# Will this change to a Trainium2 kernel pass its check?

The kernel runs 3 model parts in a row (mamba780, stable3, mt5d) on the 8 cores of one Trainium2 chip. It is written with Tile and Bass and kept as a source tree under src/, which a build step joins into one file. The check builds it, runs it in the instruction-level simulator with the race detector on, and compares the outputs with a reference. The source before the change passes.

## The change

~~~diff
--- a/src/common/stream.py
+++ b/src/common/stream.py
@@ -43,6 +43,8 @@
                     sync.wait_ge(sem, seen[sem.num])
                 seen[sem.num] = seen.get(sem.num, 0) + 16
                 sync.dma_start(out=dst, in_=src, max_dma_last_dim=LONGEST).then_inc(sem, 16)
+    def yielding(self):
+        self.depth = SHALLOW
     def hold(self, tile):
         sync = self.core.nc.sync
         sync.keepalive_nop([sync.lower_ap(tile[:])])
--- a/src/mamba780/outproj.py
+++ b/src/mamba780/outproj.py
@@ -40,7 +40,7 @@
         self.exchange.send(y[:])
         return y0
     def store(self):
-        pool, y0 = self.core.nc.gpsimd, self.y0
-        pool.dma_start(out=self.core.outs[0][:, :], in_=y0[:, : c.D])
-        pool.tensor_copy(y0[:, c.D :], y0[:, : c.TWICE])
+        nc, y0 = self.core.nc, self.y0
+        nc.sync.dma_start(out=self.core.outs[0][:, :], in_=y0[:, : c.D])
+        nc.gpsimd.tensor_copy(y0[:, c.D :], y0[:, : c.TWICE])
 
--- a/src/mt5d/layer.py
+++ b/src/mt5d/layer.py
@@ -1,14 +1,18 @@
 from src.common.exchange import Exchange
 from src.common.types import BF, CORES, F32, P
+from src.common.warm import Warmer
 from src.mt5d import attention, mlp, norm, output
 from src.mt5d import config as c
 from src.mt5d.blocks import SLOTS
 def cross_half(core, w, x, keys, values, heads):
     columns = norm.Columns(core, w, x, 1, 7, "t_hc")
     queries = attention.Queries(core, columns.gained, w.w["cq"], SLOTS, 1, "t_cqps")
+    warm = Warmer(core, 0, "cross")
+    warm.run(4, 128)
     queries.run(3)
     root = columns.root()
     heads.place(lambda: queries.run(SLOTS.count - 3), root)
+    warm.run(4, 128)
     def scores(g, i):
         cols = slice(i * c.PIECE, (i + 1) * c.PIECE)
         return [(heads.block(g, s), keys[:, SLOTS.per_group * g + s, cols]) for s in range(SLOTS.per_group)]
@@ -27,18 +31,17 @@
     core.nc.gpsimd.memset(hidden[:, n:], 0.0)
     rows = core.arena.over("t_wqkv", [c.T, CORES, c.COLS], BF, name="t_everyy")
     by_sender = hidden[:, :n].rearrange("p (r f) -> p r f", r=CORES)
-    exchange = Exchange(core, every_h[:], every_r[:], every_x[:], by_sender, rows[:], far.buffer()[:])
+    exchange = Exchange(core, every_h[:], every_r[:], every_x[:], by_sender, far.buffer()[:], rows[:])
     columns = norm.Columns(core, w, x, 2, 1, "t_hm")
     exchange.send(columns.gained[:].rearrange("p j q -> p (j q)"))
     exchange.send(columns.root()[:])
     exchange.send(x[:].rearrange("p j q -> p (j q)"))
-    hid = mlp.hidden(core, w, every_h, every_r)
-    exchange.send(hid[:].rearrange("p m t -> p (m t)"))
+    far.part()
+    exchange.send(mlp.hidden(core, w, every_h, every_r)[:].rearrange("p m t -> p (m t)"))
     residual = output.residual(core, w, every_x)
     far.part()
+    exchange.send(far.own()[:])
     exchange.send(mlp.down(core, w, hidden, residual)[:])
-    far.part()
-    exchange.send(far.own()[:])
     core.nc.sync.dma_start(out=core.outs[2][:, :], in_=rows[:].rearrange("t r f -> t (r f)"))
     far.store()
 
--- a/src/mt5d/memory.py
+++ b/src/mt5d/memory.py
@@ -1,5 +1,5 @@
 from src.common.matmul import chain
-from src.common.transpose import transpose_blocks
+from src.common.transpose import transpose
 from src.common.types import BF, P
 from src.mt5d import config as c
 def transposed(core, w):
@@ -7,7 +7,8 @@
     out = w.region.tile([P, c.KD, c.MEM], BF, name="t_memt")
     for m in range(c.MB):
         ps = core.arena.bank(2 + m % 2, [P, c.KD, P], BF, name=f"t_memps{m}")
-        transpose_blocks(core, ps, w.mem[:, m, :], range(c.KD))
+        for j in range(c.KD):
+            transpose(core, ps[:, j, :], w.mem[:, m, j :: c.KD])
         (nc.vector.tensor_copy if m % 2 else nc.scalar.copy)(out[:, :, m * P : (m + 1) * P], ps[:])
     return out
 def keys(core, w, memt):
--- a/src/mt5d/plan.py
+++ b/src/mt5d/plan.py
@@ -31,7 +31,7 @@
         load = self.core.stream.load
         for n in ("ck", "cv"):
             w = self.w[n] = self.region.tile([P, c.KD, c.SLOT], BF, name="t_w" + n)
-            load(w, (w[:], stream.rows_by_block(self._dram(n), P)))
+            load(w, (w[:].rearrange("p j c -> p (j c)"), self._dram(n).rearrange("(p j) c -> p (j c)", p=P)))
     def load_o(self, half):
         if half == 0:
             self.o = stream.Pieces(self.core, self.region, c.KD, c.KD // 2, c.D, "t_wo")
--- a/src/schedule.py
+++ b/src/schedule.py
@@ -1,5 +1,4 @@
 from src.common.consts import Consts
-from src.common.stream import SHALLOW
 from src.common.warm import Warmer
 from src.handover import Handover
 from src.mamba780 import layer as mamba
@@ -81,7 +80,7 @@
     mix.pairs(0, 8, 4, cached)
     sc.chunk()
     cached.load_last()
-    stream.depth = SHALLOW
+    stream.yielding()
     out.load_near()
     sm.row_parts(2, sc.out)
     mix.pairs(8, 8, 6, cached)
@@ -98,7 +97,6 @@
     t.load_memory_weights()
     t.load_o(0)
     t.load_o(1)
-    t.load_cq()
     mix.group_total(2)
     mix.begin(new, new_token.v)
     mix.fold(0, 24)
@@ -112,22 +110,24 @@
     mixes = handover.mixes(mix.finish(40, 48))
     mask = mt5_self.causal(core, t)
     h_self, h_cross = Heads(core, t, PAIRS, "t_qself"), Heads(core, t, SLOTS, "t_qcross")
-    Warmer(core, 7, "mixes").run(12)
+    Warmer(core, 7, "mixes").run(20)
     x2 = handover.near(out, y0)
     memt = mt5_memory.transposed(core, t)
     far = oproj.Far(core, s, mixes, out, y0, x2)
+    stream.hold(x2)
+    t.load_cq()
+    out.load_far()
     h, root, x0 = mt5_norm.first(core, t, x2)
     rows = handover.qkv(mt5_self.project(core, t, h, root))
     handover.source(mt5_memory.keys(core, t, memt), mt5_memory.values(core, t, memt))
     stream.hold(handover.keys)
     t.load_co()
-    out.load_far()
     t.load_gate_up()
     t.load_down()
+    m_out.store()
+    far.store_near()
     Warmer(core, 7, "qkv").run(6)
     xs = mt5_self.run(core, t, rows, x0, mask, h_self)
     xc = mt5.cross_half(core, t, xs, handover.keys, handover.values, h_cross)
-    m_out.store()
-    far.store_near()
     mt5.mlp_half(core, t, xc, far)
 
--- a/src/stable3/oproj.py
+++ b/src/stable3/oproj.py
@@ -34,7 +34,7 @@
         self.every = self.w.late.tile([c.B, CORES, c.FAR], BF, name="s_rest")
         return self.every
     def store_near(self):
-        self.core.nc.gpsimd.dma_start(out=self.core.outs[1][:, : c.X2], in_=self.x2[:].rearrange("p r f -> p (r f)"))
+        self.core.nc.sync.dma_start(out=self.core.outs[1][:, : c.X2], in_=self.x2[:].rearrange("p r f -> p (r f)"))
     def store(self):
         self.core.nc.sync.dma_start(out=self.core.outs[1][:, c.X2 :], in_=self.every[:].rearrange("p r f -> p (r f)"))
 
~~~

## Review

The change moves stores to the sync queue, swaps Exchange arguments in src/mt5d/layer.py and re-lays memory weights. Which files make up src/?

~~~text
$ wc -l src/*
    1 src/NAME
  206 src/build.py
   47 src/common/arena.py
   35 src/common/consts.py
   15 src/common/core.py
   25 src/common/exchange.py
    9 src/common/matmul.py
   15 src/common/norms.py
   20 src/common/softmax.py
   61 src/common/stream.py
    8 src/common/transpose.py
    9 src/common/types.py
   13 src/common/vectors.py
   14 src/common/warm.py
   37 src/handover.py
   36 src/main.py
   17 src/mamba780/config.py
   28 src/mamba780/conv.py
   39 src/mamba780/decay.py
   43 src/mamba780/inproj.py
   40 src/mamba780/layer.py
   48 src/mamba780/mix.py
   45 src/mamba780/outproj.py
   40 src/mamba780/plan.py
   31 src/mamba780/vectors.py
   61 src/mt5d/attention.py
   76 src/mt5d/blocks.py
   20 src/mt5d/config.py
   43 src/mt5d/layer.py
   27 src/mt5d/memory.py
   27 src/mt5d/mlp.py
   35 src/mt5d/norm.py
   13 src/mt5d/output.py
   57 src/mt5d/plan.py
   40 src/mt5d/selfattn.py
  132 src/schedule.py
   27 src/stable3/config.py
   54 src/stable3/fold.py
   43 src/stable3/keys.py
   31 src/stable3/norm.py
   39 src/stable3/oproj.py
  100 src/stable3/plan.py
   48 src/stable3/qkv.py
   50 src/stable3/scores.py
   47 src/stable3/softmax.py
   28 src/stable3/tables.py
   57 src/stable3/values.py
 1937 total
~~~

The listing placed the exchange in src/common/exchange.py, 25 lines, whose constructor arguments are swapped by the change. What do the last two constructor arguments mean?

~~~text
$ cat -n src/common/exchange.py | sed -n '1,25p'
1	from src.common.types import CORES
2	GROUP = [list(range(CORES))]
3	TO_ALL = "R p f -> S p R f"
4	BY_RECEIVER = "R p (S f) -> S p R f"
5	class Exchange:
6	    def __init__(self, core, *outs, stream=None):
7	        self.outs = outs
8	        self.scope = core.tc.collective(replica_groups=GROUP, shared_outs=list(outs), sems=len(outs), stream=stream)
9	        self.cc = self.scope.__enter__()
10	        self.sent = 0
11	    def send(self, *sources, patterns=None, alone=False):
12	        cc, first = self.cc, self.sent
13	        self.sent += len(sources)
14	        outs, sems = self.outs[first : self.sent], cc.sems[first : self.sent]
15	        patterns = patterns or [TO_ALL] * len(sources)
16	        incs = []
17	        for dst, src, sem, pattern in zip(outs, sources, sems, patterns):
18	            form = {"rearrange" if pattern == BY_RECEIVER else "repeat": pattern}
19	            incs.append(cc.remote_dma_broadcast_einops(dst, src, remote_sem=sem, **form))
20	        for dst, sem, inc in zip(outs, sems, incs):
21	            cc.wait_inc(sem, inc, acquire=[dst], block_collective=alone)
22	        if self.sent == len(self.outs):
23	            self.scope.__exit__(None, None, None)
24	def gather(core, dst, src, pattern=TO_ALL, stream=None):
25	    Exchange(core, dst, stream=stream).send(src, patterns=[pattern])
~~~

The listing placed the mt5d layer in src/mt5d/layer.py, 43 lines. In which order does mlp_half send, and which buffers does it pass?

~~~text
$ cat -n src/mt5d/layer.py | sed -n '1,43p'
1	from src.common.exchange import Exchange
2	from src.common.types import BF, CORES, F32, P
3	from src.mt5d import attention, mlp, norm, output
4	from src.mt5d import config as c
5	from src.mt5d.blocks import SLOTS
6	def cross_half(core, w, x, keys, values, heads):
7	    columns = norm.Columns(core, w, x, 1, 7, "t_hc")
8	    queries = attention.Queries(core, columns.gained, w.w["cq"], SLOTS, 1, "t_cqps")
9	    queries.run(3)
10	    root = columns.root()
11	    heads.place(lambda: queries.run(SLOTS.count - 3), root)
12	    def scores(g, i):
13	        cols = slice(i * c.PIECE, (i + 1) * c.PIECE)
14	        return [(heads.block(g, s), keys[:, SLOTS.per_group * g + s, cols]) for s in range(SLOTS.per_group)]
15	    def value(i, b):
16	        first = b * c.MB * c.SLOT + i * c.SLOT
17	        return values[:, first : first + P]
18	    mixed = attention.Attention(core, w, heads, c.MB, P, ((3, 5), 1, 7, 0), "t_ca").run(scores, value)
19	    weight = lambda j, m: w.w["co"][:, j * c.D + m * P : j * c.D + (m + 1) * P]
20	    return attention.add_projection(core, w, x, mixed, weight, SLOTS, 3, "t_x2")
21	def mlp_half(core, w, x, far):
22	    t, n = w.acts.tile, CORES * c.HB * c.T
23	    every_h = t([P, CORES, c.KD * c.MINE], BF, name="t_everyh")
24	    every_r = t([P, CORES, c.MINE], F32, name="t_everyr")
25	    every_x = t([P, CORES, c.KD * c.MINE], F32, name="t_everyx")
26	    hidden = t([P, n + c.PAD], BF, name="t_everyhid")
27	    core.nc.gpsimd.memset(hidden[:, n:], 0.0)
28	    rows = core.arena.over("t_wqkv", [c.T, CORES, c.COLS], BF, name="t_everyy")
29	    by_sender = hidden[:, :n].rearrange("p (r f) -> p r f", r=CORES)
30	    exchange = Exchange(core, every_h[:], every_r[:], every_x[:], by_sender, rows[:], far.buffer()[:])
31	    columns = norm.Columns(core, w, x, 2, 1, "t_hm")
32	    exchange.send(columns.gained[:].rearrange("p j q -> p (j q)"))
33	    exchange.send(columns.root()[:])
34	    exchange.send(x[:].rearrange("p j q -> p (j q)"))
35	    hid = mlp.hidden(core, w, every_h, every_r)
36	    exchange.send(hid[:].rearrange("p m t -> p (m t)"))
37	    residual = output.residual(core, w, every_x)
38	    far.part()
39	    exchange.send(mlp.down(core, w, hidden, residual)[:])
40	    far.part()
41	    exchange.send(far.own()[:])
42	    core.nc.sync.dma_start(out=core.outs[2][:, :], in_=rows[:].rearrange("t r f -> t (r f)"))
43	    far.store()
~~~

The listing placed the stable3 output projection in src/stable3/oproj.py, 39 lines. What do part, own, buffer and store do there?

~~~text
$ cat -n src/stable3/oproj.py | sed -n '1,39p'
1	from concourse import bass
2	from src.common.matmul import chain
3	from src.common.types import BF, CORES, P
4	from src.stable3 import config as c
5	def residual(core, x, first, width):
6	    return core.consts.shift[:], x[:, bass.ds(core.pid * width + first, width)]
7	def head(every, h):
8	    first = h // c.HEADS * c.HEADS * c.B + h % c.HEADS
9	    return every[:, first : first + c.HEADS * (P - 1) + 1 : c.HEADS]
10	def near(core, w, every, out, x):
11	    ps = core.arena.bank(5, [P, c.NEAR], name="s_nearps")
12	    pairs = [residual(core, x, 0, c.NEAR)]
13	    chain(core.nc, ps[:], pairs + [(head(every, h), out.near[:, h, :]) for h in range(c.D // c.E)])
14	    own = w.late.tile([c.B, c.NEAR], BF, name="s_ynear")
15	    core.nc.vector.tensor_copy(own[:], ps[: c.B, :])
16	    return own
17	class Far:
18	    def __init__(self, core, w, every, out, x, x2):
19	        self.core, self.w, self.mixes, self.out, self.x, self.x2 = core, w, every, out, x, x2
20	        self.done, self.heads = 0, c.D // c.E
21	    def part(self):
22	        if self.done == 0:
23	            self.ps = self.core.arena.bank(0, [P, c.FAR], name="s_farps")
24	            lhsT, rhs = residual(self.core, self.x, c.X2, c.FAR)
25	            self.core.nc.tensor.matmul(self.ps[:], lhsT=lhsT, rhs=rhs, start=True, stop=False)
26	        for h in range(self.done, self.done + self.heads // 2):
27	            self.core.nc.tensor.matmul(self.ps[:], lhsT=head(self.mixes, h), rhs=self.out.far[h * 2 // self.heads][:, h % (self.heads // 2), :], start=False, stop=h == self.heads - 1)
28	        self.done += self.heads // 2
29	    def own(self):
30	        own = self.w.late.tile([c.B, c.FAR], BF, name="s_yfar")
31	        self.core.nc.vector.tensor_copy(own[:], self.ps[: c.B, :])
32	        return own
33	    def buffer(self):
34	        self.every = self.w.late.tile([c.B, CORES, c.FAR], BF, name="s_rest")
35	        return self.every
36	    def store_near(self):
37	        self.core.nc.gpsimd.dma_start(out=self.core.outs[1][:, : c.X2], in_=self.x2[:].rearrange("p r f -> p (r f)"))
38	    def store(self):
39	        self.core.nc.sync.dma_start(out=self.core.outs[1][:, c.X2 :], in_=self.every[:].rearrange("p r f -> p (r f)"))
~~~

Exchange pairs outs with sends by order, and the swapped outs follow the swapped sends. Open hazards: bank 0 of s_farps shared with other work; the (p j) weight layout. How does the arena place banks and overlays?

~~~text
$ cat -n src/common/arena.py | sed -n '1,47p'
1	from src.common.types import BF, BYTES, F32
2	BANK = 2048
3	SBUF_PLAN = {
4	    "kt": (0, 71_680),
5	    "vc": (71_680, 51_200),
6	    "vlast": (0, 10_240),
7	    "l1": (71_680, 51_200),
8	    "wqkv": (122_880, 38_496),
9	    "so": (122_880, 20_480),
10	    "l2b": (143_360, 17_920),
11	    "mw": (161_376, 33_952),
12	    "l2": (161_376, 33_952),
13	    "keep": (195_328, 17_248),
14	    "tw": (10_240, 61_440),
15	    "tm": (71_680, 51_200),
16	    "l3": (161_376, 33_952),
17	}
18	def size_of(shape, dtype):
19	    need = BYTES[dtype]
20	    for n in shape[1:]:
21	        need *= n
22	    return -(-need // 32) * 32
23	class Region:
24	    def __init__(self, arena, name):
25	        self.arena, self.name = arena, name
26	        self.at, self.size = SBUF_PLAN[name]
27	        self.end = self.at + self.size
28	    def tile(self, shape, dtype=BF, name=None):
29	        need = size_of(shape, dtype)
30	        assert self.at + need <= self.end, f"region {self.name} is full at {name}: {need} > {self.end - self.at}"
31	        offset, self.at = self.at, self.at + need
32	        return self.arena.place(offset, shape, dtype, name)
33	class Arena:
34	    def __init__(self, sbuf, psum):
35	        self.sbuf, self.psum = sbuf, psum
36	        self.places = {}
37	    def region(self, name):
38	        return Region(self, name)
39	    def place(self, offset, shape, dtype, name):
40	        self.places[name] = (offset, size_of(shape, dtype))
41	        return self.sbuf.tile(list(shape), dtype, offset=offset, name=name)
42	    def over(self, old, shape, dtype=BF, name=None):
43	        at, size = self.places[old]
44	        assert size_of(shape, dtype) <= size, f"{name} does not fit over {old}"
45	        return self.place(at, shape, dtype, name)
46	    def bank(self, first, shape, dtype=F32, name=None):
47	        return self.psum.tile(list(shape), dtype, offset=first * BANK, name=name)
~~~

The change alters the layout of the cross weights to (p j) and the slice of mem to j::KD. Do keys and values in src/mt5d/memory.py contract memt and the weights on the same j?

~~~text
$ cat -n src/mt5d/memory.py | sed -n '1,27p'
1	from src.common.matmul import chain
2	from src.common.transpose import transpose_blocks
3	from src.common.types import BF, P
4	from src.mt5d import config as c
5	def transposed(core, w):
6	    nc = core.nc
7	    out = w.region.tile([P, c.KD, c.MEM], BF, name="t_memt")
8	    for m in range(c.MB):
9	        ps = core.arena.bank(2 + m % 2, [P, c.KD, P], BF, name=f"t_memps{m}")
10	        transpose_blocks(core, ps, w.mem[:, m, :], range(c.KD))
11	        (nc.vector.tensor_copy if m % 2 else nc.scalar.copy)(out[:, :, m * P : (m + 1) * P], ps[:])
12	    return out
13	def keys(core, w, memt):
14	    nc, keys = core.nc, w.mem_side.tile([c.SLOT, c.MEM], BF, name="t_ckown")
15	    for i in range(2):
16	        cols = slice(i * c.PIECE, (i + 1) * c.PIECE)
17	        ps = core.arena.bank(3 + i, [c.SLOT, c.PIECE], name=f"t_ckps{i}")
18	        chain(nc, ps[:], [(w.w["ck"][:, j, :], memt[:, j, cols]) for j in range(c.KD)])
19	        (nc.vector.tensor_copy if i else nc.scalar.copy)(keys[:, cols], ps[:])
20	    return keys
21	def values(core, w, memt):
22	    nc, values = core.nc, w.mem_side.tile([P, c.MB, c.SLOT], BF, name="t_cvown")
23	    ps = core.arena.bank(2, [P, c.MB, c.SLOT], name="t_cvps")
24	    for m in range(c.MB):
25	        chain(nc, ps[:, m, :], [(memt[:, j, m * P : (m + 1) * P], w.w["cv"][:, j, :]) for j in range(c.KD)])
26	    nc.vector.tensor_copy(values[:], ps[:])
27	    return values
~~~

The tiles of ck and cv that get the (p j) layout have the shape P, KD, SLOT in the diff of src/mt5d/plan.py. What do src/mt5d/config.py lines hold?

~~~text
$ grep -rnE . src/mt5d/config.py
1:from src.common.types import CORES, P
2:T = 96
3:MINE = T // CORES
4:D = 768
5:KD = D // P
6:HEADS = 12
7:E = 64
8:GROUPS = 2
9:ROWS = HEADS // GROUPS * MINE
10:MEM = 640
11:MB = MEM // P
12:SLOT = D // CORES
13:PIECE = MEM // 2
14:PAD = 32
15:HID = 2048 // CORES
16:HB = HID // P
17:COLS = D // CORES
18:SCALE = 0.125
19:EPS = 1e-6
20:MASKED = -(2.0**100)
~~~

In src/mt5d/memory.py the change calls transpose of src/common/transpose.py with a strided source j::KD, in place of transpose_blocks. How do the two handle source and destination?

~~~text
$ grep -rnE . src/common/transpose.py
1:def transpose(core, out, in_):
2:    n = in_.shape[0]
3:    ident = core.consts.ident if out.dtype == core.consts.ident[:].dtype else core.consts.ident32
4:    return core.nc.tensor.transpose(out, in_, ident[:n, :n])
5:def transpose_blocks(core, out, src, blocks):
6:    width = out.shape[0]
7:    for i, j in enumerate(blocks):
8:        transpose(core, out[:, i, :], src[:, j * width : (j + 1) * width])
~~~

src/mt5d/layer.py takes output.residual from src/mt5d/output.py. s_farps opened by far.part before output.residual would be accessed again after it. Which bank, dtype and readers has the PSUM tile there?

~~~text
$ cat -n src/mt5d/output.py | sed -n '1,13p'
1	from concourse import bass
2	from src.common.transpose import transpose
3	from src.common.types import CORES, F32, P
4	from src.mt5d import config as c
5	def residual(core, w, every):
6	    by_block = core.arena.over("t_wcq", [P, c.KD, CORES, c.MINE], F32, name="t_everyxj")
7	    core.nc.gpsimd.tensor_copy(by_block[:], every[:].rearrange("p r (j q) -> p j r q", q=c.MINE))
8	    ps = core.arena.bank(0, [c.T, c.D], name="t_xps")
9	    for j in range(c.KD):
10	        transpose(core, ps[:, j * P : (j + 1) * P], by_block[:, j, :, :].rearrange("p r q -> p (r q)"))
11	    out = w.acts.tile([c.T, c.COLS], F32, name="t_xrows")
12	    core.nc.vector.tensor_copy(out[:], ps[:, bass.ds(core.pid * c.COLS, c.COLS)])
13	    return out
~~~

The read showed t_xps on bank 0 with no dtype, so arena.bank's F32 default holds: 768 columns of 4 bytes, banks 0 and 1, read by a vector copy. What do the docs say of a tile placed by offset over one that is used again later?

~~~text
$ grep -rnE 'offset=|overlap|released? (when|by|after|at)|last (use|access|read)|slot.*(wait|cycle|deadlock)|deadlock' docs
(library or docs, not printed)
~~~

The grep in docs/ pointed to docs/trainium-docs/programming-models/02-tile.md lines 29 to 65. What happens if the older tile placed there is used after the newer one is written?

~~~text
$ cat -n docs/trainium-docs/programming-models/02-tile.md | sed -n '44,68p'
(library or docs, not printed)
~~~

By the Tile page, the first write to a tile placed with offset= is held back until every tile written before it on the same bytes has had its last use, so t_xps waits for the copy in far.own. s_farps's second part follows t_xps in the source; does src/main.py fix the order by hand or leave it to the scheduler?

~~~text
$ cat -n src/main.py | sed -n '1,36p'
1	from src import schedule
2	from src.common.arena import Arena
3	from src.common.core import Core
4	from src.common.stream import Stream
5	ALL = ("core_a", "core_b", "hbm")
6	def input_shard_spec():
7	    cols = (None, ALL)
8	    return {
9	        "mamba780_w_z": cols,
10	        "mamba780_w_dt": cols,
11	        "mamba780_dt_bias": (ALL,),
12	        "mamba780_a_log": (ALL,),
13	        "mamba780_skip": (ALL,),
14	        "mamba780_g_o": (ALL,),
15	        "mamba780_w_o": (ALL, None),
16	        "stable3_w_q": cols,
17	        "stable3_w_k": cols,
18	        "stable3_w_v": cols,
19	        "stable3_k_past": (None, ALL, None, None),
20	        "stable3_v_past": (None, ALL, None, None),
21	        "mt5d_w_q": cols,
22	        "mt5d_w_ck": cols,
23	        "mt5d_w_cv": cols,
24	        "mt5d_w_k": cols,
25	        "mt5d_w_v": cols,
26	        "mt5d_w_gate": cols,
27	        "mt5d_w_up": cols,
28	        "mt5d_w_down": cols,
29	    }
30	def tile_stack_mamba780_stable3_mt5d_kernel(tc, ins, outs):
31	    nc = tc.nc
32	    with tc.sbuf_pool(name="arena", bufs=1) as sbuf, tc.psum_pool(name="banks", bufs=1) as psum:
33	        core = Core(tc, ins, outs, Arena(sbuf, psum))
34	        core.stream = Stream(core)
35	        with tc.manual_schedule():
36	            schedule.run(core)
~~~

src/main.py line 35 runs the schedule inside tc.manual_schedule, so the traced order likely stands on each engine. PE then has far.part, the t_xps transposes, the second far.part, in that order. The semantics of manual_schedule are still open. Does the check stop on the bank 0 cycle?

## Verdict

1. The change calls far.part before mlp.hidden and output.residual; before, the first part followed output.residual.
2. s_farps lies on bank 0 (src/stable3/oproj.py line 23) and is used until the copy in own, after the second part. t_xps is 96 by 768 F32 from bank 0 (src/mt5d/output.py line 8), 3072 bytes per partition against BANK 2048, so it covers banks 0 and 1.
3. By the Tile page, a tile placed with offset= gets its first write only after each tile already written on the same bytes has had its last use. Before, s_farps waited for the vector copy at line 12, which nothing later blocked. Now the transposes at line 10 wait for own's copy, which needs the second part's matmuls. Those stand behind the transposes on nc.tensor, and src/main.py line 35 sets manual_schedule, which likely keeps that order. The cycle should fire.
4. Exchange pairs outs with sends by position; both are swapped alike. ck and cv rows become p*6+j, and the slice j::KD gives memt the same rows, so keys and values agree.

Forecast: deadlock.

## The check

~~~text
tile_stack_mamba780_stable3_mt5d.py: 45 modules, 1783 lines
E   concourse.bass_interp.DeadlockException: Deadlock detected!
E   Tile t_xps_3075 (needed by I-3076, InstMatmult from src/common/transpose.py:4) is waiting for a slot of tag 'offset=0 bytes=4096 bufs=1 align_bytes=32' of pool 'banks' (bufs=1); live tiles on the bytes of that tag's free slots: s_farps_3020.
E   If tiles on the same bytes must be live at the same time, give one of them other bytes, for example with offset= or a larger ring window.
Core 0 deadlocked waiting for tile slot t_xps_3075 (space=PSUM, bytes=524288, tag=Some("offset=0 bytes=4096 bufs=1 align_bytes=32_banks_98")) in I-3076
(cores stuck: [0]; every core's waits and its program are in check.log)
1 failed
~~~

## Finding the cause

The check answered yes: it stopped at the build with t_xps_3075 waiting for a slot on bytes held by s_farps_3020. The lines read put t_xps on banks 0 and 1. Does the kernel pass with s_farps on bank 2?

The message names t_xps_3075, whose first write at src/common/transpose.py line 4 waits for bytes that s_farps_3020 holds. In src/mt5d/layer.py the change added far.part ahead of mlp.hidden, so s_farps on bank 0 (src/stable3/oproj.py line 23) is written before output.residual opens t_xps. That tile has 3072 bytes per partition from bank 0, so it covers banks 0 and 1. Its transposes wait for the last use of s_farps, the vector copy in own, which needs the second far.part. Those matmuls stand behind the transposes on nc.tensor under manual_schedule. Before the change the first part followed residual. Bank 2 is taken by no tile opened in the lines read between the first part and own.

~~~diff
--- a/src/stable3/oproj.py
+++ b/src/stable3/oproj.py
@@ -20,7 +20,7 @@
         self.done, self.heads = 0, c.D // c.E
     def part(self):
         if self.done == 0:
-            self.ps = self.core.arena.bank(0, [P, c.FAR], name="s_farps")
+            self.ps = self.core.arena.bank(2, [P, c.FAR], name="s_farps")
             lhsT, rhs = residual(self.core, self.x, c.X2, c.FAR)
             self.core.nc.tensor.matmul(self.ps[:], lhsT=lhsT, rhs=rhs, start=True, stop=False)
         for h in range(self.done, self.done + self.heads // 2):
~~~

The build should get past t_xps, since s_farps then shares no bank with hidden, residual or down. The kernel likely passes; the remaining risk is in the stream counts of the loads moved earlier, which were not read to the end.

~~~text
tile_stack_mamba780_stable3_mt5d.py: 45 modules, 1783 lines
Relative error of output 0 in the simulator: 4.538e-03
Relative error of output 1 in the simulator: 5.551e-03
Relative error of output 2 in the simulator: 8.191e-03
1 passed
~~~

## Why

In src/mt5d/layer.py the change traces the first far.part ahead of output.residual and leaves the second behind it. s_farps and t_xps both start on PSUM bank 0. By docs/trainium-docs/programming-models/02-tile.md, a tile's first write is held until earlier-written tiles on those bytes are used for the last time. For s_farps that is the copy in own, which needs the second part's matmuls, traced on nc.tensor after the transposes into t_xps. The build stopped with t_xps_3075 waiting and s_farps_3020 live. Moving only s_farps to bank 2 passed, which bears out the shared bank.

In these runs, sharing bank 0 held where all uses of t_xps were traced before the first write to s_farps, and failed where they were traced between its two parts; that interleaving held with s_farps on bank 2.

Read before the verdict: src/common/exchange.py:1-25, src/mt5d/layer.py:1-43, src/stable3/oproj.py:1-39, src/common/arena.py:1-47, src/mt5d/memory.py:1-27, src/mt5d/output.py:1-13, docs/trainium-docs/programming-models/02-tile.md:44-68, src/main.py:1-36.
